# Will this change to a Trainium2 kernel pass its check?

The kernel runs 3 model parts in a row (mamba780, stable3, mt5d) on the 8 cores of one Trainium2 chip. It is written with Tile and Bass and kept as a source tree under src/, which a build step joins into one file. The check builds it, runs it in the instruction-level simulator with the race detector on, and compares the outputs with a reference. The source before the change passes.

## The change

~~~diff
--- a/src/schedule.py
+++ b/src/schedule.py
@@ -32,9 +32,8 @@
         m_load.weights(g, m, ins, at, at.pid)
         s_load.cache(g, s.k, ins["stable3_k_past"], range(1))
         s_vectors = g.stream.vectors("s_vectors", nc.sync, s_load.vectors(s, ins))
-        s_load.cache(g, s.k, ins["stable3_k_past"], range(1, 6))
-        s_load.cache(g, s.k, ins["stable3_k_past"], range(6, 12), (0, 384, 640))
-        s_load.projections(g, s, ins, range(5))
+        s_load.cache(g, s.k, ins["stable3_k_past"], range(1, 12))
+        s_load.projections(g, s, ins)
         switch(g, LOG_EXP)
         at.ready = consts.build(g)
         at.cleared = links.clear(g, m)
@@ -69,7 +68,7 @@
     x.gather(m.y0[:], m.y[:], "R p c -> S p R c")
     nc.gpsimd.dma_start(out=by_core(outs[0][:, :]), in_=m.y0[:])
     with g.section("turn b"):
-        turns.turn("ADADADADADADAD")
+        turns.turn("ADADADADADA")
 def stable(g, m, s, t, at, x, ins, outs, turns):
     nc = g.nc
     with g.section("attention"):
@@ -98,7 +97,8 @@
         scores.rows(g, s, at, 0, scored[0])
         scores.scores(g, s, at, 1)
         scored.append(at.scored)
-        scores.scores(g, s, at, 2)
+        turns.turn("AAA")
+        scores.scores(g, s, at, 2, turns.free)
         softmax.powers(g, s, at, 0)
         scores.rows(g, s, at, 1, scored[1])
         softmax.weights(g, s, at, 0)
--- a/src/stable3/load.py
+++ b/src/stable3/load.py
@@ -8,22 +8,17 @@
         for s in range(2):
             loads.append((p.turn, p.turn[:, i, c.ROT * s:c.ROT * (s + 1)], get(name)[0:1, :].to_broadcast([c.B, c.ROT])))
     return loads
-def projections(g, p, ins, groups):
-    tickets = {}
-    for i in groups:
-        tile, tickets[i] = p.w[i], []
+def projections(g, p, ins):
+    for i, tile in enumerate(p.w):
         for j, name in enumerate(("w_q", "w_k", "w_v")):
             rows = ins["stable3_" + name].rearrange("(p k) c -> p k c", k=c.KT)[:, c.GROUP * i:c.GROUP * (i + 1), :]
-            tickets[i].append(g.stream.load(tile, tile[:, j], rows, run=256))
-    return tickets
-def cache(g, tiles, source, loads=range(2 * c.PAIRS // c.IN_TILE), cuts=(0, c.ROW)):
+            g.stream.load(tile, tile[:, j], rows, run=256)
+def cache(g, tiles, source, loads=range(2 * c.PAIRS // c.IN_TILE)):
     tickets = []
     for first in (c.IN_LOAD * i for i in loads):
         tile, at = tiles[first // c.IN_TILE][:].rearrange("p (m x) -> p m x", x=c.ROW), first % c.IN_TILE
         rows = source[2 * first:2 * (first + c.IN_LOAD)].rearrange("(m q) h (hi lo) e -> (q h hi) m (lo e)", q=2, lo=c.LOW)
-        for a, b in zip(cuts, cuts[1:]):
-            ticket = g.stream.load(tiles[first // c.IN_TILE], tile[:, at:at + c.IN_LOAD, a:b], rows[:, :, a:b])
-        tickets.append(ticket)
+        tickets.append(g.stream.load(tiles[first // c.IN_TILE], tile[:, at:at + c.IN_LOAD, :], rows))
     return tickets
 def head_weights(g, p, ins, pid):
     rows = ins["stable3_w_o"].rearrange("(k p) c -> p k c", p=c.HEAD)
--- a/src/stable3/scores.py
+++ b/src/stable3/scores.py
@@ -1,8 +1,8 @@
 from src.stable3 import config as c
-def scores(g, p, at, n):
+def scores(g, p, at, n, turned=()):
     nc, pe, dve = g.nc, g.pe, g.dve
     banks = g.arena.pairs[n % 2]
-    for ready in at.qb.values():
+    for ready in [*at.qb.values(), *turned]:
         nc.tensor.wait_ge(*ready)
     if n == 1:
         nc.tensor.wait_ge(g.act.sem, at.k_raw)
~~~

## Review

The diff cuts the last three letters of "turn b", puts an "AAA" turn before scores n=2 in the attention section and passes turns.free as extra waits on the tensor engine. What order of calls does src/schedule.py give up to line 80, and which arguments do turns receive there?

~~~text
$ cat -n src/schedule.py | sed -n '1,80p'
1	from types import SimpleNamespace
2	from concourse import mybir
3	import concourse.bass as bass
4	from src.common import consts
5	from src.common.clock import warm
6	from src.common.tables import EXP_TANH, LOG_EXP, switch
7	from src.mamba780 import conv, decay, finish, gate, links, mix
8	from src.mamba780 import load as m_load
9	from src.mamba780 import norm as m_norm
10	from src.mt5d import add_out, cross_attention, forward, own_attention, prepare, source
11	from src.mt5d import load as t_load
12	from src.mt5d import norm as t_norm
13	from src.stable3 import config as sc
14	from src.stable3 import keys, masks, out, project, queries, scores, softmax, values
15	from src.stable3 import load as s_load
16	from src.stable3 import norm as s_norm
17	Engine = mybir.EngineType
18	ORDERED = {Engine.PE, Engine.Activation, Engine.DVE, Engine.Pool}
19	INT32 = mybir.dt.int32
20	def by_core(columns):
21	    return columns.rearrange("t (r c) -> t r c", r=8)
22	def mamba(g, m, s, t, at, x, ins, outs, turns):
23	    nc = g.nc
24	    with g.section("mamba in"):
25	        at.x = g.stream.vectors("m_x", nc.scalar, [(m.x, m.x[:], ins["mamba780_x"][:, :])])
26	        at.early = g.stream.vectors("m_early", nc.scalar, m_load.early(m, ins))
27	        at.rows = g.stream.vectors("rows", nc.scalar, g.vectors.loads)
28	        at.pid = nc.sync.partition_id()
29	        at.late = g.stream.vectors("m_late", nc.sync, m_load.late(m, ins, at.pid))
30	        at.w_pair = g.stream.vectors("m_pair", nc.sync, m_load.pair(m, ins))
31	        m_load.gate(g, m, ins, at)
32	        m_load.weights(g, m, ins, at, at.pid)
33	        s_load.cache(g, s.k, ins["stable3_k_past"], range(1))
34	        s_vectors = g.stream.vectors("s_vectors", nc.sync, s_load.vectors(s, ins))
35	        s_load.cache(g, s.k, ins["stable3_k_past"], range(1, 6))
36	        s_load.cache(g, s.k, ins["stable3_k_past"], range(6, 12), (0, 384, 640))
37	        s_load.projections(g, s, ins, range(5))
38	        switch(g, LOG_EXP)
39	        at.ready = consts.build(g)
40	        at.cleared = links.clear(g, m)
41	        queries.clear(g, s)
42	        masks.masks(g, s, at)
43	        s_norm.constants(g, s, s_vectors)
44	        conv.diagonals(g, m, at, range(3, 5), at.early, 7)
45	        m_norm.norm(g, m, at)
46	        decay.steps(g, m, at)
47	        warm(g, 5, 4)
48	        switch(g, EXP_TANH)
49	        conv.diagonals(g, m, at, range(0, 3), at.late, 6)
50	        at.pair = conv.conv(g, m, at, m.w_pair, at.w_pair, (3, 2), (4, 5))
51	        decay.fade(g, m, at)
52	        at.vectors = g.vectors.turn(g, at.rows, 7)
53	        gate.gate(g, m, at)
54	        links.links(g, m, at)
55	        conv.skips(g, m, at)
56	        at.val = conv.conv(g, m, at, m.w_val, at.w_val, (0, 3), (6, 7))
57	        warm(g, 5, 5)
58	        links.weighted(g, m, at)
59	        warm(g, 5, 3)
60	        mix.mix(g, m, at)
61	        warm(g, 5, 3)
62	        mix.parts(g, m, at)
63	        switch(g, LOG_EXP)
64	    x.deal(m.every[:].bitcast(INT32), m.mine[:].bitcast(INT32), "R p S c -> S p R c")
65	    with g.section("turn a"):
66	        turns.turn("ADADADADADADADAD")
67	    with g.section("mamba out"):
68	        finish.finish(g, m, at)
69	    x.gather(m.y0[:], m.y[:], "R p c -> S p R c")
70	    nc.gpsimd.dma_start(out=by_core(outs[0][:, :]), in_=m.y0[:])
71	    with g.section("turn b"):
72	        turns.turn("ADADADADADADAD")
73	def stable(g, m, s, t, at, x, ins, outs, turns):
74	    nc = g.nc
75	    with g.section("attention"):
76	        own = s_load.residual(g, s, m.y0, nc.gpsimd.partition_id())
77	        s_norm.stats(g, s, at, m.y0)
78	        warm(g, 2, 14, m.y0)
79	        s_norm.norm(g, s, at, m.y0)
80	        warm(g, 2, 6)
~~~

The lines gave turns.turn("ADADADADADADAD") at line 72 in turn b, loads of the cache on lines 33, 35 and 36 and of projections on line 37; the attention order past line 80 was not shown. What stands around scores n=2 in lines 81 to 150, and are turns built there?

~~~text
$ cat -n src/schedule.py | sed -n '81,160p'
81	        project.project(g, s, at)
82	        v_loads = s_load.cache(g, s.v, ins["stable3_v_past"], range(8))
83	        nc.sync.wait_ge(*own)
84	        nc.sync.wait_ge(g.pe.sem, at.h_read)
85	        v_loads += s_load.cache(g, s.v, ins["stable3_v_past"], range(8, 12))
86	        s_load.head_weights(g, s, ins, at.pid)
87	        for names, tiles in ((("w_q", "w_k", "w_v"), (t.wq, t.wk, t.wv)), (("w_ck", "w_cv", "w_cq"), (t.wck, t.wcv, t.wcq))):
88	            t_load.heads(g, ins, at.pid, names, tiles)
89	        s_load.rest_weights(g, s, ins, at.pid)
90	        values.clear(g, s, at)
91	        project.turn(g, s, at)
92	        project.product(g, s, at)
93	        queries.queries(g, s, at)
94	        scores.scores(g, s, at, 0)
95	        scored = [at.scored]
96	        project.spread(g, s, at)
97	        softmax.new_scores(g, s, at)
98	        scores.rows(g, s, at, 0, scored[0])
99	        scores.scores(g, s, at, 1)
100	        scored.append(at.scored)
101	        scores.scores(g, s, at, 2)
102	        softmax.powers(g, s, at, 0)
103	        scores.rows(g, s, at, 1, scored[1])
104	        softmax.weights(g, s, at, 0)
105	        softmax.powers(g, s, at, 1)
106	        scores.rows(g, s, at, 2, at.scored)
107	        softmax.weights(g, s, at, 1)
108	        softmax.powers(g, s, at, 2)
109	        softmax.weights(g, s, at, 2)
110	        nc.sync.wait_ge(g.pe.sem, at.scored)
111	        t_load.rows(g, ins, "mem", t.mem)
112	        values.values(g, s, at, v_loads, 0)
113	        values.values(g, s, at, v_loads, 1)
114	        values.new_weights(g, s, at)
115	        values.values(g, s, at, v_loads, 2)
116	        values.finish(g, s, at)
117	    x.gather(s.every[:, :32 * sc.B].rearrange("p (r h b) -> p r h b", r=8, h=sc.HEADS), s.mix[:], "R p h b -> S p R h b")
118	    src = source.Source(g, t)
119	    with g.section("source"):
120	        prepare.prepare(g, t)
121	        src.turn("ADADAD")
122	    with g.section("head out"):
123	        span = slice(0, sc.HEAD_OUT)
124	        out.add(g, s.y_head, s.x_head, 2, span, out.multiply(g, s, s.wo_head, 2, span))
125	    x.gather(t.x[:], s.y_head[:], "R p c -> S p R c")
126	    with g.section("source keys"):
127	        src.keys(0)
128	        src.keys(1)
129	    return src
130	def decoder(g, s, t, at, x, ins, outs, src):
131	    nc = g.nc
132	    every1, every2 = (e[:].rearrange("p (r t) -> p r t", r=8) for e in (t.every1, t.every2))
133	    with g.section("own attention"):
134	        t_norm.norm(g, t, at, t.x, 0)
135	        nc.sync.wait_ge(g.pe.sem, g.pe.n)
136	        t_load.out_weights(g, ins, "w_o", t.wo)
137	        own_attention.projections(g, t, at)
138	        own_attention.scores(g, t, at)
139	        src.values()
140	        own_attention.mix(g, t, at)
141	    x.gather(every1, t.mix[:], "R p t -> S p R t")
142	    with g.section("clock a"):
143	        warm(g, 7, 13)
144	    mid, tail = slice(0, sc.MID_OUT), slice(sc.MID_OUT, sc.REST_OUT)
145	    with g.section("cross attention"):
146	        halves = add_out.add_out(g, t, at, t.every1, t.wo, t.x, t.x1)
147	        nc.sync.wait_ge(g.pe.sem, at.added)
148	        t_load.out_weights(g, ins, "w_co", t.wco)
149	        for name, tile in (("w_gate", t.wg), ("w_up", t.wu), ("w_down", t.wd)):
150	            t_load.rows(g, ins, name, tile)
151	        t_norm.norm(g, t, at, t.x1, 1, halves)
152	        q = t_norm.project(g, t, at, t.wcq, 3)
153	        t_norm.spread(g, t, at)
154	        t_norm.queries(g, t, at, q, 3)
155	        cross_attention.scores(g, t, at)
156	        done = out.multiply(g, s, s.wo_rest, 2, mid)
157	        cross_attention.softmax(g, t, at)
158	        cross_attention.mix(g, t, at)
159	        out.add(g, s.y_rest, s.x_rest, 2, mid, done)
160	    x.gather(every2, t.cmix[:], "R p t -> S p R t")
~~~

Lines 92 to 109 showed the order product, queries, scores 0, spread, new_scores, rows 0, scores 1, scores 2, powers 0, with keys imported on line 14 and turns passed in as an argument. The change reads turns.free: what does the class in src/stable3/keys.py count as free, in which banks do its turns write, and who evicts them?

~~~text
$ cat -n src/stable3/keys.py | sed -n '1,60p'
1	from src.common.arena import BF16
2	from src.common.clock import warm
3	from src.stable3 import config as c
4	class Keys:
5	    def __init__(self, g, p):
6	        self.g, self.p, self.count, self.free, self.open = g, p, 0, [None, None], None
7	    def turn(self, engines, warm_bank=None):
8	        g = self.g
9	        nc, pe, act, dve = g.nc, g.pe, g.act, g.dve
10	        if self.open is not g.open:
11	            self.open, self.free = g.open, [None, None]
12	        start = self.count // c.TURNS
13	        for letter in engines:
14	            tile, at = self.p.k[self.count // c.TURNS], self.count % c.TURNS
15	            flat = tile[:, 1024 * at:1024 * at + 1024]
16	            side = self.count % 2
17	            ps = g.arena.bank(6 + side, BF16)
18	            if self.free[side]:
19	                nc.tensor.wait_ge(*self.free[side])
20	            for i in range(8):
21	                last = nc.tensor.transpose(ps[:, 128 * i:128 * i + 128], flat[:, 128 * i:128 * i + 128], g.consts.ident[:])
22	            done = pe.up(last)
23	            if warm_bank is not None:
24	                warm(g, warm_bank, 2)
25	            count, engine, copy = (act, nc.scalar, nc.scalar.copy) if letter == "A" else (dve, nc.vector, nc.vector.tensor_copy)
26	            engine.wait_ge(pe.sem, done)
27	            self.free[side] = count.sem, count.up(copy(flat, ps))
28	            self.count += 1
29	        g.finished(g.consts.ident, g.arena.pairs[3], *self.p.k[start:-(-self.count // c.TURNS)])
~~~

In src/stable3/keys.py, lines 17 to 27 put turns in banks 6 and 7, lines 10 to 11 drop free in a new section, and line 27 records one eviction per bank. What do scores, its rows and the k_raw wait in src/stable3/scores.py read and write, in which banks, and on which key tiles?

~~~text
$ cat -n src/stable3/scores.py | sed -n '1,60p'
1	from src.stable3 import config as c
2	def scores(g, p, at, n):
3	    nc, pe, dve = g.nc, g.pe, g.dve
4	    banks = g.arena.pairs[n % 2]
5	    for ready in at.qb.values():
6	        nc.tensor.wait_ge(*ready)
7	    if n == 1:
8	        nc.tensor.wait_ge(g.act.sem, at.k_raw)
9	    elif n == 2:
10	        nc.tensor.wait_ge(dve.sem, at.st[0])
11	    for i in range(c.IN_THIRD):
12	        pair = c.IN_THIRD * n + i
13	        tile, done = p.k[pair // c.IN_TILE], 0
14	        for j, (first, shifts) in enumerate(c.CUTS):
15	            count, chunk, col = len(shifts), 128 * (5 * (pair % c.IN_TILE) + j), 64 * i + 8 * first
16	            last = nc.tensor.matmul(banks[:, col:col + 8 * count], tile[:, chunk:chunk + 128], p.qb[:, done:done + count, :, 2 * pair:2 * pair + 2],
17	                                    start=(i % 8, j) == (0, 0), stop=(i % 8, j) == (7, 4), skip_group_check=True)
18	            done += count
19	    at.scored = pe.up(last)
20	    g.finished(p.qb, *p.k[2 * n:2 * n + 2], banks)
21	def rows(g, p, at, n, scored):
22	    nc, pe, dve = g.nc, g.pe, g.dve
23	    banks = g.arena.pairs[n % 2]
24	    nc.vector.wait_ge(pe.sem, scored)
25	    for quarter in range(4):
26	        quad = slice(32 * quarter, 32 * quarter + 32)
27	        src = banks[quad, :].rearrange("p (i s a l q) -> p q a s i l", s=c.LOW, a=2, l=2, q=2)[:, quarter // 2, quarter % 2]
28	        at.st[n] = dve.up(nc.vector.transpose(p.st[quad, n, :], src))
29	    g.finished(p.st, banks)
~~~

Also open from lines 97 to 109 of src/schedule.py: the softmax calls run beside the moved turn. Which banks, tiles and semaphores does src/stable3/softmax.py read?

~~~text
$ cat -n src/stable3/softmax.py | sed -n '1,60p'
1	from concourse import mybir
2	from src.stable3 import config as c
3	Act, Alu, Axis = mybir.ActivationFunctionType, mybir.AluOpType, mybir.AxisListType
4	def new_scores(g, p, at):
5	    nc, pe, act, dve = g.nc, g.pe, g.act, g.dve
6	    at.mask = dve.up(nc.vector.tensor_scalar(p.mask[:], p.by_side[:].unsqueeze(1).unsqueeze(3).to_broadcast([128, c.LOW, 2, 16]), -c.HIDE, c.HIDE, Alu.mult, Alu.add))
7	    ps = g.arena.bank(6)[:, :c.THIRDS]
8	    nc.tensor.wait_ge(dve.sem, at.s_spread)
9	    done = pe.up(nc.tensor.matmul(ps, p.s_spread[:].rearrange("p q a i l -> p (q a i l)"), p.third[:], start=True, stop=True))
10	    nc.scalar.wait_ge(pe.sem, done)
11	    at.new = act.up(nc.scalar.copy(p.new[:], ps))
12	    g.finished(p.s_spread, p.third, p.new, p.by_side, p.mask, g.arena.pairs[3])
13	def powers(g, p, at, n):
14	    nc, act, dve = g.nc, g.act, g.dve
15	    one = slice(n, n + 1)
16	    nc.vector.wait_ge(dve.sem, max(at.st[n], at.mask))
17	    nc.vector.wait_ge(act.sem, at.new)
18	    top = dve.up(nc.vector.tensor_tensor_reduce(p.st[:, n, :], p.st[:, n, :], p.mask[:].rearrange("p s l i -> p (s l i)"), 1.0, p.new[:, one],
19	                                                Alu.add, Alu.max, p.top[:, one]))
20	    nc.vector.wait_ge(dve.sem, top)
21	    shift = dve.up(nc.vector.tensor_scalar(p.shift_by[:, one], p.top[:, one], -c.SCALE, None, Alu.mult))
22	    nc.scalar.wait_ge(dve.sem, shift)
23	    act.up(nc.scalar.activation(p.e[:, n, :], p.st[:, n, :], Act.Exp, bias=p.shift_by[:, one], scale=c.SCALE, accum_out=p.total[:, one]))
24	    at.powers[n] = act.up(nc.scalar.activation(p.p_new[:, one], p.new[:, one], Act.Exp, bias=p.shift_by[:, one], scale=c.SCALE))
25	    g.finished(p.top, p.st, p.mask, p.shift_by, p.e, p.total, p.p_new, p.new)
26	def weights(g, p, at, n):
27	    nc, act, dve, pool = g.nc, g.act, g.dve, g.pool
28	    one = slice(n, n + 1)
29	    nc.vector.wait_ge(act.sem, at.powers[n])
30	    total = dve.up(nc.vector.tensor_tensor(p.total[:, one], p.total[:, one], p.p_new[:, one], Alu.add))
31	    nc.vector.wait_ge(dve.sem, total)
32	    inverse = dve.up(nc.vector.reciprocal(p.inverse[:, one], p.total[:, one]))
33	    nc.vector.wait_ge(dve.sem, inverse)
34	    scaled = dve.up(nc.vector.tensor_scalar(p.p[:, n, :], p.e[:, n, :], p.inverse[:, one], None, Alu.mult))
35	    at.p_new = dve.up(nc.vector.tensor_tensor(p.p_new[:, one], p.p_new[:, one], p.inverse[:, one], Alu.mult))
36	    nc.vector.wait_ge(dve.sem, scaled)
37	    nc.vector.wait_ge(pool.sem, at.pb_zero)
38	    for quarter in range(4):
39	        quad = slice(32 * quarter, 32 * quarter + 32)
40	        at.pb[n] = dve.up(nc.vector.transpose(p.pb[quad, n, :, :, 2 * quarter:2 * quarter + 2], p.p[quad, n, :].rearrange("p (s x) -> p s x", s=c.LOW)))
41	    g.finished(p.e, p.total, p.p_new, p.inverse, p.p, p.pb)
~~~

In src/stable3/softmax.py, lines 7 to 11 write new scores to bank 6 and let the scalar engine copy them out, the bank that src/stable3/keys.py lines 16 and 17 take for even counts. Where are k_raw and at.new set or waited on, and who else uses banks 6 and 7?

~~~text
$ grep -rnE 'k_raw|at\.new\b|arena\.(bank|pairs)|TURNS|IN_TILE|IN_THIRD|THIRDS =|\.turn\(|Keys\(' src/stable3
src/stable3/norm.py:39:        ps = g.arena.bank(bank)
src/stable3/norm.py:50:    g.finished(y0, p.mean, p.h, p.rstd, p.gain, p.ht, k.ident, g.arena.pairs[0], g.arena.pairs[2], g.arena.pairs[3])
src/stable3/queries.py:14:        ps = g.arena.bank(bank, BF16)[:, :2 * c.HEADS * c.B]
src/stable3/queries.py:25:    g.finished(p.q, p.qb, k.ident, g.arena.pairs[0], g.arena.pairs[2])
src/stable3/config.py:17:THIRDS, IN_THIRD = 3, 16
src/stable3/config.py:21:IN_TILE = 8
src/stable3/config.py:23:TURNS = IN_TILE * ROW // 1024
src/stable3/values.py:17:    ps = g.arena.bank(6)[:c.B, :c.HEADS]
src/stable3/values.py:22:    g.finished(p.p_spread, p.by_pair, p.p_new, p.by_head, p.new_diag, k.ident32, g.arena.pairs[3])
src/stable3/values.py:25:    mix = g.arena.bank(5)[:, :c.HEADS * c.B].rearrange("p (h b) -> p b h", h=c.HEADS)
src/stable3/values.py:27:    for i in range(c.IN_THIRD):
src/stable3/values.py:28:        pair = c.IN_THIRD * n + i
src/stable3/values.py:31:        tile = p.v[pair // c.IN_TILE]
src/stable3/values.py:33:            first, edge = c.ROW * (pair % c.IN_TILE) + c.HEAD * s, (pair % c.IN_LOAD, s) == (c.IN_LOAD - 1, c.LOW - 1)
src/stable3/values.py:38:    g.finished(p.pb, *p.v[2 * n:2 * n + 2], g.arena.pairs[2])
src/stable3/values.py:41:    mix = g.arena.bank(5)[:c.HEAD, :c.HEADS * c.B].rearrange("p (h b) -> p h b", h=c.HEADS)
src/stable3/values.py:48:    g.finished(p.v_new, p.new_diag, p.mix, g.arena.pairs[2])
src/stable3/project.py:11:            last = nc.tensor.matmul(g.arena.bank(2 + i)[:c.B, :c.OWN], p.ht[:, kt, :], tile[:, i, kt % c.GROUP, :],
src/stable3/project.py:14:    g.finished(p.ht, *p.w, *g.arena.pairs[1:3])
src/stable3/project.py:18:    at.k_raw = act.up(nc.scalar.copy(p.k_raw[:].rearrange("p h e -> p (h e)"), g.arena.bank(3)[:c.B, :c.OWN]))
src/stable3/project.py:19:    act.up(nc.scalar.copy(p.v_new[:], g.arena.bank(4)[:c.B, :c.OWN]))
src/stable3/project.py:21:    at.turned = rotate(g, p, nc.vector, dve, g.arena.bank(2)[:c.B, :c.OWN].rearrange("p (h e) -> p h e", h=c.HEADS), p.q[:, :, c.PAD:c.PAD + c.HEAD], 0)
src/stable3/project.py:22:    g.finished(p.q, p.k_raw, p.v_new, p.turn, p.straight, p.swap, *g.arena.pairs[1:3])
src/stable3/project.py:34:    nc.gpsimd.wait_ge(act.sem, at.k_raw)
src/stable3/project.py:35:    turned = rotate(g, p, nc.gpsimd, pool, p.k_raw[:], p.k_new[:], 1)
src/stable3/project.py:39:    g.finished(p.q, p.k_raw, p.k_new, p.turn, p.straight, p.swap, p.product)
src/stable3/plan.py:9:        self.k = [keys.take(f"s_k{i}", [128, c.IN_TILE * c.ROW], BF16) for i in range(c.PAIRS // c.IN_TILE)]
src/stable3/plan.py:10:        self.v = [values.take(f"s_v{i}", [128, c.IN_TILE * c.ROW], BF16) for i in range(c.PAIRS // c.IN_TILE)]
src/stable3/plan.py:20:            ("ht", [128, c.KT, c.B], BF16), ("q", [c.B, c.HEADS, 2 * c.PAD + c.HEAD], BF16), ("k_new", [c.B, c.HEADS, c.HEAD], BF16), ("straight", [c.B, 2, c.HEADS, 2 * c.ROT], F32), ("swap", [c.B, 2, c.HEADS, 2, c.ROT], F32), ("k_raw", [c.B, c.HEADS, c.HEAD], F32),
src/stable3/plan.py:36:            ("pb", [128, c.THIRDS, c.LOW, c.IN_THIRD, 2 * c.HEADS], BF16), ("p_spread", [128, c.THIRDS, 32], F32),
src/stable3/scores.py:4:    banks = g.arena.pairs[n % 2]
src/stable3/scores.py:8:        nc.tensor.wait_ge(g.act.sem, at.k_raw)
src/stable3/scores.py:11:    for i in range(c.IN_THIRD):
src/stable3/scores.py:12:        pair = c.IN_THIRD * n + i
src/stable3/scores.py:13:        tile, done = p.k[pair // c.IN_TILE], 0
src/stable3/scores.py:15:            count, chunk, col = len(shifts), 128 * (5 * (pair % c.IN_TILE) + j), 64 * i + 8 * first
src/stable3/scores.py:23:    banks = g.arena.pairs[n % 2]
src/stable3/load.py:19:def cache(g, tiles, source, loads=range(2 * c.PAIRS // c.IN_TILE), cuts=(0, c.ROW)):
src/stable3/load.py:22:        tile, at = tiles[first // c.IN_TILE][:].rearrange("p (m x) -> p m x", x=c.ROW), first % c.IN_TILE
src/stable3/load.py:25:            ticket = g.stream.load(tiles[first // c.IN_TILE], tile[:, at:at + c.IN_LOAD, a:b], rows[:, :, a:b])
(52 lines in all)
~~~

Set before new_scores, k_raw comes from src/stable3/project.py line 18; the list shows no at.new, as 40 of 52 lines appeared; the other users of pair 3 in that list are norm and values. Where are finished, section, bank, stream load, and the semaphore counts defined?

~~~text
$ grep -rnE 'def (finished|section|bank|load|vectors|up|take|turn|warm)\b|class |pairs =|at\.new\b|Keys\(|def __init__' src
src/stable3/values.py:14:    pairs = p.by_pair[:].rearrange("p i q -> p (i q)").unsqueeze(1).to_broadcast(shape)
src/stable3/project.py:15:def turn(g, p, at):
src/stable3/plan.py:3:class Plan:
src/stable3/plan.py:4:    def __init__(self, r):
src/stable3/plan.py:5:        def take(region, name, shape, dtype):
src/stable3/load.py:3:def vectors(p, ins):
src/stable3/softmax.py:11:    at.new = act.up(nc.scalar.copy(p.new[:], ps))
src/stable3/softmax.py:17:    nc.vector.wait_ge(act.sem, at.new)
src/stable3/keys.py:4:class Keys:
src/stable3/keys.py:5:    def __init__(self, g, p):
src/stable3/keys.py:7:    def turn(self, engines, warm_bank=None):
src/mamba780/plan.py:3:class Plan:
src/mamba780/plan.py:4:    def __init__(self, r):
src/mamba780/plan.py:7:        def take(region, name, shape, dtype):
src/schedule.py:186:    turns = keys.Keys(g, s)
src/common/clock.py:3:def warm(g, bank, count, behind=None):
src/common/section.py:1:class Count:
src/common/section.py:2:    def __init__(self, tc, name):
src/common/section.py:4:    def up(self, instruction):
src/common/section.py:8:class Program:
src/common/section.py:9:    def __init__(self, tc, arena, consts, vectors, stream):
src/common/section.py:13:    def section(self, name):
src/common/section.py:15:    def finished(self, *tensors):
src/common/section.py:19:class Section:
src/common/section.py:20:    def __init__(self, program, name):
src/common/arena.py:5:class Region:
src/common/arena.py:6:    def __init__(self, arena, start, end):
src/common/arena.py:10:    def take(self, name, shape, dtype, owner=None):
src/common/arena.py:21:class Arena:
src/common/arena.py:22:    def __init__(self, nc, stack):
src/common/arena.py:28:        self.pairs = [nc.alloc_psum_tensor(f"pair{i}", [128, 1024], F32) for i in range(4)]
src/common/arena.py:29:    def bank(self, i, dtype=F32):
src/common/stream.py:2:class Stream:
src/common/stream.py:3:    def __init__(self, tc):
src/common/stream.py:10:    def load(self, tensor, out, source, run=None):
src/common/stream.py:23:    def vectors(self, name, engine, loads, *sources):
src/common/consts.py:4:class Consts:
src/common/consts.py:5:    def __init__(self, region):
src/common/consts.py:7:        def take(name, shape, dtype):
src/common/vectors.py:3:class Vectors:
(54 lines in all)
~~~

The printed lines place Count, Program and Section in src/common/section.py, Arena pairs in src/common/arena.py and loads in src/common/stream.py; at.new was printed at softmax lines 11 and 17, with 14 of 54 lines cut. Does finished or section order a bank's next user within one section?

~~~text
$ cat -n src/common/section.py | sed -n '1,60p'
1	class Count:
2	    def __init__(self, tc, name):
3	        self.sem, self.n = tc.alloc_semaphore(name), 0
4	    def up(self, instruction):
5	        instruction.then_inc(self.sem, 1)
6	        self.n += 1
7	        return self.n
8	class Program:
9	    def __init__(self, tc, arena, consts, vectors, stream):
10	        self.tc, self.nc, self.arena, self.consts, self.vectors, self.stream = tc, tc.nc, arena, consts, vectors, stream
11	        self.pe, self.act, self.dve, self.pool = (Count(tc, n) for n in ("pe", "act", "dve", "pool"))
12	        self.open = None
13	    def section(self, name):
14	        return Section(self, name)
15	    def finished(self, *tensors):
16	        for count in (self.pe, self.act, self.dve, self.pool):
17	            if count.n:
18	                self.open.done.setdefault((count.sem, count.n), []).extend(t[:] for t in tensors)
19	class Section:
20	    def __init__(self, program, name):
21	        self.program, self.done = program, {}
22	        self.guard = program.tc.tile_critical(name=name, done=self.done)
23	    def __enter__(self):
24	        p = self.program
25	        for count in (p.pe, p.act, p.dve, p.pool):
26	            count.n = 0
27	        p.open = self
28	        p.stream.enter(self.done)
29	        self.guard.__enter__()
30	        return self
31	    def __exit__(self, *error):
32	        self.program.open = None
33	        return self.guard.__exit__(*error)
~~~

Whether the scalar copy of new scores is awaited by the tensor engine remains to be settled by a complete list. Which lines of src make the tensor engine wait on the scalar engine's semaphore, on act counts, or on values recorded as at.new, and does any fall between new_scores and scores 2?

~~~text
$ grep -rnE 'at\.new\b|tensor\.wait_ge|engine\.wait_ge|def bank|arena\.bank\(6|at\.qb\b' src
src/stable3/norm.py:37:    nc.tensor.wait_ge(dve.sem, at.h)
src/stable3/queries.py:11:    nc.tensor.wait_ge(dve.sem, at.turned)
src/stable3/queries.py:16:            nc.tensor.wait_ge(*free[bank])
src/stable3/queries.py:23:        engine.wait_ge(pe.sem, done)
src/stable3/queries.py:24:        free[bank] = at.qb[letter] = count.sem, count.up(copy(p.qb[:, 2 * i:2 * i + 2].rearrange("p i h b -> p (i h b)"), ps))
src/stable3/values.py:16:    nc.tensor.wait_ge(dve.sem, spread)
src/stable3/values.py:17:    ps = g.arena.bank(6)[:c.B, :c.HEADS]
src/stable3/values.py:26:    nc.tensor.wait_ge(dve.sem, at.pb[n])
src/stable3/values.py:30:            nc.tensor.wait_ge(*tickets[pair // c.IN_LOAD])
src/stable3/values.py:42:    nc.tensor.wait_ge(dve.sem, at.new_diag)
src/stable3/project.py:6:    nc.tensor.wait_ge(dve.sem, at.ht_dve)
src/stable3/project.py:7:    nc.tensor.wait_ge(act.sem, at.ht_act)
src/stable3/project.py:30:    engine.wait_ge(count.sem, crossed)
src/stable3/scores.py:5:    for ready in at.qb.values():
src/stable3/scores.py:6:        nc.tensor.wait_ge(*ready)
src/stable3/scores.py:8:        nc.tensor.wait_ge(g.act.sem, at.k_raw)
src/stable3/scores.py:10:        nc.tensor.wait_ge(dve.sem, at.st[0])
src/stable3/softmax.py:7:    ps = g.arena.bank(6)[:, :c.THIRDS]
src/stable3/softmax.py:8:    nc.tensor.wait_ge(dve.sem, at.s_spread)
src/stable3/softmax.py:11:    at.new = act.up(nc.scalar.copy(p.new[:], ps))
src/stable3/softmax.py:17:    nc.vector.wait_ge(act.sem, at.new)
src/stable3/keys.py:17:            ps = g.arena.bank(6 + side, BF16)
src/stable3/keys.py:19:                nc.tensor.wait_ge(*self.free[side])
src/stable3/keys.py:26:            engine.wait_ge(pe.sem, done)
src/mamba780/mix.py:8:    nc.tensor.wait_ge(dve.sem, at.skip)
src/mamba780/mix.py:9:    nc.tensor.wait_ge(dve.sem, at.vd)
src/mamba780/mix.py:24:    nc.tensor.wait_ge(*at.w_o)
src/mamba780/mix.py:25:    nc.tensor.wait_ge(dve.sem, at.mg)
src/mamba780/mix.py:35:    nc.tensor.wait_ge(act.sem, at.m2)
src/mamba780/norm.py:8:    nc.tensor.wait_ge(pool.sem, at.ready["ident"])
src/mamba780/norm.py:9:    nc.tensor.wait_ge(*at.x)
src/mamba780/norm.py:20:    nc.tensor.wait_ge(pool.sem, at.ready["after32"])
src/mamba780/norm.py:32:    nc.tensor.wait_ge(dve.sem, diag)
src/mamba780/decay.py:7:    nc.tensor.wait_ge(dve.sem, at.xt)
src/mamba780/decay.py:30:    nc.tensor.wait_ge(dve.sem, at.adt_up)
src/mamba780/links.py:14:    nc.tensor.wait_ge(dve.sem, at.pair)
src/mamba780/links.py:25:    nc.tensor.wait_ge(dve.sem, at.val)
src/mamba780/gate.py:8:    nc.tensor.wait_ge(*at.w_z)
src/mamba780/conv.py:8:    nc.tensor.wait_ge(g.pool.sem, at.ready["ident"])
src/mamba780/conv.py:9:    nc.tensor.wait_ge(*ticket)
(67 lines in all)
~~~

The printed lines of Section and finished issue no wait_ge, and in softmax the sole printed wait on at.new is the vector wait at line 17; the list was cut, 40 of 67. Turns in bank 6 therefore may overwrite before the copy. What waits does src/stable3/project.py put on the tensor engine through spread, and does k_raw there come after new_scores?

~~~text
$ cat -n src/stable3/project.py | sed -n '1,60p'
1	from concourse import mybir
2	from src.stable3 import config as c
3	Act, Alu, Axis = mybir.ActivationFunctionType, mybir.AluOpType, mybir.AxisListType
4	def project(g, p, at):
5	    nc, pe, act, dve = g.nc, g.pe, g.act, g.dve
6	    nc.tensor.wait_ge(dve.sem, at.ht_dve)
7	    nc.tensor.wait_ge(act.sem, at.ht_act)
8	    for kt in range(c.KT):
9	        tile = p.w[kt // c.GROUP]
10	        for i in range(3):
11	            last = nc.tensor.matmul(g.arena.bank(2 + i)[:c.B, :c.OWN], p.ht[:, kt, :], tile[:, i, kt % c.GROUP, :],
12	                                    start=kt == 0, stop=kt == c.KT - 1)
13	    at.qkv = pe.up(last)
14	    g.finished(p.ht, *p.w, *g.arena.pairs[1:3])
15	def turn(g, p, at):
16	    nc, pe, act, dve = g.nc, g.pe, g.act, g.dve
17	    nc.scalar.wait_ge(pe.sem, at.qkv)
18	    at.k_raw = act.up(nc.scalar.copy(p.k_raw[:].rearrange("p h e -> p (h e)"), g.arena.bank(3)[:c.B, :c.OWN]))
19	    act.up(nc.scalar.copy(p.v_new[:], g.arena.bank(4)[:c.B, :c.OWN]))
20	    nc.vector.wait_ge(pe.sem, at.qkv)
21	    at.turned = rotate(g, p, nc.vector, dve, g.arena.bank(2)[:c.B, :c.OWN].rearrange("p (h e) -> p h e", h=c.HEADS), p.q[:, :, c.PAD:c.PAD + c.HEAD], 0)
22	    g.finished(p.q, p.k_raw, p.v_new, p.turn, p.straight, p.swap, *g.arena.pairs[1:3])
23	def rotate(g, p, engine, count, source, out, i):
24	    shape = [c.B, c.HEADS, 2 * c.ROT]
25	    count.up(engine.tensor_tensor(p.straight[:, i], source[:, :, :2 * c.ROT], p.turn[:, 0, :].unsqueeze(1).to_broadcast(shape), Alu.mult))
26	    for s in range(2):
27	        sin = p.turn[:, 1, c.ROT * s:c.ROT * (s + 1)].unsqueeze(1).to_broadcast([c.B, c.HEADS, c.ROT])
28	        crossed = count.up(engine.tensor_tensor(p.swap[:, i, :, s, :], source[:, :, c.ROT * (1 - s):c.ROT * (2 - s)], sin, Alu.mult))
29	    count.up(engine.tensor_copy(out[:, :, 2 * c.ROT:], source[:, :, 2 * c.ROT:]))
30	    engine.wait_ge(count.sem, crossed)
31	    return count.up(engine.tensor_tensor(out[:, :, :2 * c.ROT], p.straight[:, i], p.swap[:, i].rearrange("p h s r -> p h (s r)"), Alu.add))
32	def product(g, p, at):
33	    nc, act, dve, pool = g.nc, g.act, g.dve, g.pool
34	    nc.gpsimd.wait_ge(act.sem, at.k_raw)
35	    turned = rotate(g, p, nc.gpsimd, pool, p.k_raw[:], p.k_new[:], 1)
36	    nc.gpsimd.wait_ge(pool.sem, turned)
37	    nc.gpsimd.wait_ge(dve.sem, at.turned)
38	    at.product = pool.up(nc.gpsimd.tensor_tensor(p.product[:], p.q[:, :, c.PAD:c.PAD + c.HEAD], p.k_new[:], Alu.mult))
39	    g.finished(p.q, p.k_raw, p.k_new, p.turn, p.straight, p.swap, p.product)
40	def spread(g, p, at):
41	    nc, dve = g.nc, g.dve
42	    nc.vector.wait_ge(g.pool.sem, at.product)
43	    summed = dve.up(nc.vector.tensor_reduce(p.s_new[:], p.product[:], Axis.X, Alu.add))
44	    nc.vector.wait_ge(dve.sem, summed)
45	    shape = [c.B, 2, 16, 2]
46	    new = p.s_new[:].rearrange("p (a l) -> p a l", a=2).unsqueeze(2).to_broadcast(shape)
47	    for q in range(2):
48	        at.s_spread = dve.up(nc.vector.tensor_tensor(p.s_spread[:, q], p.by_seq[:, q].unsqueeze(1).unsqueeze(3).to_broadcast(shape), new, Alu.mult))
49	    g.finished(p.product, p.s_new, p.s_spread, p.by_seq)
~~~

The diff also joins the split cache loads and loads every projection group without an explicit range, both through g.stream.load, which src/common/stream.py defines at line 10. What queue, tickets and done entries does Stream keep per load, and could fewer loads shift a count that a later wait reads?

~~~text
$ cat -n src/common/stream.py | sed -n '1,60p'
1	DEPTH = 8
2	class Stream:
3	    def __init__(self, tc):
4	        self.tc, self.nc = tc, tc.nc
5	        self.ring = [tc.alloc_semaphore(f"load{i}") for i in range(DEPTH)]
6	        self.counts, self.issued, self.done = [0] * DEPTH, 0, None
7	        self.flight = DEPTH
8	    def enter(self, done):
9	        self.counts, self.done = [0] * DEPTH, done
10	    def load(self, tensor, out, source, run=None):
11	        slot = self.issued % DEPTH
12	        sem = self.ring[slot]
13	        if self.counts[slot]:
14	            self.nc.sync.wait_ge(sem, self.counts[slot])
15	        before = (self.issued - self.flight) % DEPTH
16	        if self.flight < DEPTH and self.counts[before]:
17	            self.nc.sync.wait_ge(self.ring[before], self.counts[before])
18	        self.nc.sync.dma_start(out=out, in_=source, **({"max_dma_last_dim": run} if run else {})).then_inc(sem, 16)
19	        self.issued += 1
20	        self.counts[slot] += 16
21	        self.done[(sem, self.counts[slot])] = [tensor[:]]
22	        return sem, self.counts[slot]
23	    def vectors(self, name, engine, loads, *sources):
24	        sem, count = self.tc.alloc_semaphore(name), 16 * len(loads)
25	        for _, out, source in loads:
26	            engine.dma_start(out=out, in_=source).then_inc(sem, 16)
27	        self.done[(sem, count)] = [t[:] for t in {id(t): t for t in [*sources, *(t for t, _, _ in loads)]}.values()]
28	        return sem, count
~~~

The file src/common/arena.py, whose class Arena was listed at its line 21, holds pair allocation on line 28 and bank on line 29. Does bank(6) with the default type and bank(6, BF16) name the same PSUM bytes, so that the three columns of new scores lie under a transposed turn?

~~~text
$ cat -n src/common/arena.py | sed -n '1,40p'
1	from concourse import mybir
2	from src.common import memory
3	BF16, F32 = mybir.dt.bfloat16, mybir.dt.float32
4	BYTES = {BF16: 2, F32: 4}
5	class Region:
6	    def __init__(self, arena, start, end):
7	        self.arena, self.start, self.end, self.at = arena, start, end, start
8	    def again(self, skip=0):
9	        return Region(self.arena, self.start + skip, self.end)
10	    def take(self, name, shape, dtype, owner=None):
11	        count = BYTES[dtype]
12	        for n in shape[1:]:
13	            count *= n
14	        at = (self.at + 31) // 32 * 32
15	        assert at + count <= self.end, f"{name}: {at + count - self.end} bytes too many"
16	        self.at = at + count
17	        tensor = self.arena.nc.alloc_sbuf_tensor_at(name, list(shape), dtype, offset=self.arena.base + at)
18	        if owner is not None:
19	            owner.append(tensor)
20	        return tensor
21	class Arena:
22	    def __init__(self, nc, stack):
23	        self.nc = nc
24	        slab = stack.enter_context(nc.sbuf_tensor("arena", [128, memory.SIZE], mybir.dt.uint8))
25	        self.base = nc.lookup_mloc(slab).addr
26	        for name, (start, end) in memory.SPANS.items():
27	            setattr(self, name, Region(self, start, end))
28	        self.pairs = [nc.alloc_psum_tensor(f"pair{i}", [128, 1024], F32) for i in range(4)]
29	    def bank(self, i, dtype=F32):
30	        span = self.pairs[i // 2][:, 512 * (i % 2):512 * (i % 2) + 512]
31	        return span if dtype is F32 else span.bitcast(dtype)
~~~

Banks of both types come from one span, so new scores and a turn share bank 6. Stream lines show slot counts travelling with each ticket, and project's tensor waits precede new_scores. Two points stay open: the length of p.w and the loads' slot counts as run. Does the race detector report the unordered scalar read and tensor write of bank 6?

## Verdict

1. The change cuts "turn b" to 11 letters, puts "AAA" between scores 1 and scores 2 in attention, and merges cache loads.
2. Old guard: the turns ended in "turn b", a section before new_scores used bank 6.
3. New: keys.py lines 10-11 empty free in the new section. Turn a has 16 letters and turn b 11, so the counts are 27, 28, 29: banks 7, 6, 7 (line 17). Count 28 meets free[0] None and waits for no earlier eviction (line 18).
4. Bank 6: softmax.py line 9 writes new scores there, and line 11 copies them on the scalar engine. arena.py lines 30-31 give the same bytes to both types. The tensor engine runs only scores 1 and count 27 in between; scores.py lines 5-8 wait for qb and k_raw, counted in queries and project.turn before at.new. at.st[0] is waited on after the turn and its vector chain does not pass at.new. finished (section.py 15-18) issues no wait itself. So count 28's write is unordered with the copy: the hazard should fire, though scores 1 likely gives it time.
5. Key tiles: scores 2 waits for both free entries, covering counts 28 and 29; 27 precedes 29 on the scalar engine. Closed.
6. Cycle: the scalar copy of new scores needs only the earlier matmul, and turn copies need earlier transposes. Closed on the lines read.
7. Loads: tickets carry their own slot count (stream.py 20-22). The length of p.w was not read: open, but light.

Forecast: data race.

## The check

~~~text
tile_stack_mamba780_stable3_mt5d.py: 43 modules, 1545 lines
E   concourse.bass_interp.WorkerRaceCondition: Worker process crashed during simulation: 1 (exit code 1), 2 (exit code 1), 3 (exit code 1), 4 (exit code 1), 5 (exit code 1), 6 (exit code 1), 7 (exit code 1), 8 (exit code 1)
E   Worker 1 raised bass_rust.PsumBankConflict: PSUM bank conflict (core 0): PE WRITE(pair3) and the earlier Activation READ(pair3) both use PSUM bank 6, partitions 0-31, and nothing orders them: the earlier instruction is Activation instruction #70 and engine PE is only synchronized with Activation instructions through #69. Two engines may not access one 2048-byte PSUM bank within the same 32-partition quadrant at the same time, reads included and whether or not their bytes overlap (here partitions 0-127 on Activation and 0-127 on PE): the bank is one single-ported RAM per partition and the hardware does not arbitrate. On trn2 the NEFF runs to completion and NRT reports TRAINIUM_NC_ERROR_TYPE_PSUM_COLLISION (NRT_EXEC_COMPLETED_WITH_ERR, code 1004), a colliding read can return corrupted data and a colliding Activation or DVE write is mostly dropped; measured for every pairing of a PE write, an Activation read or write and a DVE read or write in one block, clean across quadrants and across banks. Order the two with a semaphore wait, or put them on different banks. (neuron-cc's schedul
E   Prior Instruction I-1527 : ACT TensorCopy wait:S[pe]>=71 out=[dt.float32@timed_kernel/s_new_195_set:[[3, 128], [1, 3]]] in=[dt.float32@pair3_set:[[1024, 128], [1, 3]]]  update:S[act]++1 layer=timed_kernel
E   Current Instruction I-1626 :  PE Matmult out=[dt.bfloat16@pair3_set:[[2048, 128], [1, 128]]] in=[dt.bfloat16@timed_kernel/ident_94_set:[[128, 128], [1, 128]], dt.bfloat16@timed_kernel/s_k5_160_set+3072:[[5120, 128], [1, 128]]] start_tensor_calc=True stop_tensor_calc=True is_transpose=True tile_size=(128, 128) tile_position=(0, 0)  layer=timed_kernel
E   Prior READ AP: PhysicalAccessPattern(ap=[[1024, 128], [1, 3]], offset=0, dtype=dt.float32, dynamic_ap_info=None, memref='pair3', memsetref='pair3_set', shape_register=None, bass_ap=None)
E   Current WRITE AP: PhysicalAccessPattern(ap=[[2048, 128], [1, 128]], offset=0, dtype=dt.bfloat16, dynamic_ap_info=None, memref='pair3', memsetref='pair3_set', shape_register=None, bass_ap=None)
E   Prior Instruction Traceback:
E     File "test_sim_stack_mamba780_stable3_mt5d.py", line 1161, in test_tile_stack_mamba780_stable3_mt5d
E       _rtest()
E     File "test_sim_stack_mamba780_stable3_mt5d.py", line 867, in test_tile_stack_mamba780_stable3_mt5d
E       _ret = tile_stack_mamba780_stable3_mt5d_kernel(tc, ins, outs)
E     File "src/main.py:33, in tile_stack_mamba780_stable3_mt5d_kernel
E       schedule__run(g, m, s, t, common_exchange__Exchange(cc), ins, outs)
E     File "src/schedule.py:188, in schedule__run
E       src = schedule__stable(g, m, s, t, at, x, ins, outs, turns)
E     File "src/schedule.py:96, in schedule__stable
E       stable3_softmax__new_scores(g, s, at)
E     File "src/stable3/softmax.py:11, in stable3_softmax__new_scores
E       at.new = act.up(nc.scalar.copy(p.new[:], ps))
E   Current Instruction Traceback:
E     File "test_sim_stack_mamba780_stable3_mt5d.py", line 1161, in test_tile_stack_mamba780_stable3_mt5d
E       _rtest()
E     File "test_sim_stack_mamba780_stable3_mt5d.py", line 867, in test_tile_stack_mamba780_stable3_mt5d
E       _ret = tile_stack_mamba780_stable3_mt5d_kernel(tc, ins, outs)
E     File "src/main.py:33, in tile_stack_mamba780_stable3_mt5d_kernel
E       schedule__run(g, m, s, t, common_exchange__Exchange(cc), ins, outs)
E     File "src/schedule.py:188, in schedule__run
E       src = schedule__stable(g, m, s, t, at, x, ins, outs, turns)
E     File "src/schedule.py:100, in schedule__stable
E       turns.turn("AAA")
E     File "src/stable3/keys.py:21, in turn
E       last = nc.tensor.transpose(ps[:, 128 * i:128 * i + 128], flat[:, 128 * i:128 * i + 128], g.consts.ident[:])
E   (The other workers' errors are in this exception's `raised`, and on stderr.)
1 failed
~~~

## Finding the cause

The detector did report it: the transpose at keys.py line 21, reading s_k5, meets the scalar copy at softmax.py line 11 in bank 6 with PE synchronised with Activation through #69 and the copy being #70. Printed earlier, norm also finishes pair 3. Which banks does src/stable3/norm.py use, and who evicts them before the turns?

~~~text
$ cat -n src/stable3/norm.py | sed -n '20,60p'
20	    square = dve.up(nc.vector.tensor_tensor(p.mean2[:], p.mean[:], p.mean[:], Alu.mult))
21	    nc.vector.wait_ge(act.sem, squares)
22	    var = dve.up(nc.vector.scalar_tensor_tensor(p.var[:], p.sq[:, 0:1], 2.0, p.sq[:, 1:2], Alu.mult, Alu.add))
23	    nc.vector.wait_ge(dve.sem, var)
24	    var = dve.up(nc.vector.scalar_tensor_tensor(p.var[:], p.var[:], 1.0 / c.D, p.mean2[:], Alu.mult, Alu.subtract))
25	    nc.scalar.wait_ge(dve.sem, var)
26	    log = act.up(nc.scalar.activation(p.log[:], p.var[:], Act.Ln, bias=k.eps6[:]))
27	    nc.scalar.wait_ge(act.sem, log)
28	    at.rstd = act.up(nc.scalar.activation(p.rstd[:], p.log[:], Act.Exp, scale=-0.5))
29	    g.finished(y0, p.sums, p.weights, p.mean, p.h, p.sq, p.var, p.mean2, p.log, p.rstd, k.eps6)
30	PARTS = ((0, "D", range(0, 5)), (1, "A", range(5, 10)), (5, "D", range(10, 15)), (7, "A", range(15, 18)), (6, "D", range(18, c.KT)))
31	def norm(g, p, at, y0):
32	    nc, k, pe, act, dve = g.nc, g.consts, g.pe, g.act, g.dve
33	    x = y0[:].rearrange("p r c -> p (r c)")
34	    nc.vector.wait_ge(act.sem, at.rstd)
35	    for out, cols in ((slice(0, c.INNER), slice(0, c.INNER)), (slice(c.INNER, c.D), slice(0, c.REPEAT))):
36	        at.h = dve.up(nc.vector.tensor_scalar(p.h[:, out], x[:, cols], p.mean[:], p.rstd[:], Alu.add, Alu.mult))
37	    nc.tensor.wait_ge(dve.sem, at.h)
38	    for bank, letter, tiles in PARTS:
39	        ps = g.arena.bank(bank)
40	        for i, kt in enumerate(tiles):
41	            turned = nc.tensor.matmul(ps[:, c.B * i:c.B * i + c.B], p.h[:, kt::c.KT], k.ident[:, 32:], start=True, stop=True)
42	        at.h_read = pe.up(turned)
43	        (nc.scalar if letter == "A" else nc.vector).wait_ge(pe.sem, at.h_read)
44	        for i, kt in enumerate(tiles):
45	            src, gain, bias = ps[:, c.B * i:c.B * i + c.B], p.gain[:, 0, kt:kt + 1], p.gain[:, 1, kt:kt + 1]
46	            if letter == "A":
47	                at.ht_act = act.up(nc.scalar.activation(p.ht[:, kt, :], src, Act.Identity, scale=gain, bias=bias))
48	            else:
49	                at.ht_dve = dve.up(nc.vector.tensor_scalar(p.ht[:, kt, :], src, gain, bias, Alu.mult, Alu.add))
50	    g.finished(y0, p.mean, p.h, p.rstd, p.gain, p.ht, k.ident, g.arena.pairs[0], g.arena.pairs[2], g.arena.pairs[3])
~~~

A wait for at.new needs a place ahead of the turn that fills bank 6. Which lines of src/schedule.py surround turns.turn("AAA"), and is at.new already set by the call order there?

~~~text
$ cat -n src/schedule.py | sed -n '88,112p'
88	        s_load.rest_weights(g, s, ins, at.pid)
89	        values.clear(g, s, at)
90	        project.turn(g, s, at)
91	        project.product(g, s, at)
92	        queries.queries(g, s, at)
93	        scores.scores(g, s, at, 0)
94	        scored = [at.scored]
95	        project.spread(g, s, at)
96	        softmax.new_scores(g, s, at)
97	        scores.rows(g, s, at, 0, scored[0])
98	        scores.scores(g, s, at, 1)
99	        scored.append(at.scored)
100	        turns.turn("AAA")
101	        scores.scores(g, s, at, 2, turns.free)
102	        softmax.powers(g, s, at, 0)
103	        scores.rows(g, s, at, 1, scored[1])
104	        softmax.weights(g, s, at, 0)
105	        softmax.powers(g, s, at, 1)
106	        scores.rows(g, s, at, 2, at.scored)
107	        softmax.weights(g, s, at, 1)
108	        softmax.powers(g, s, at, 2)
109	        softmax.weights(g, s, at, 2)
110	        nc.sync.wait_ge(g.pe.sem, at.scored)
111	        t_load.rows(g, ins, "mem", t.mem)
112	        values.values(g, s, at, v_loads, 0)
~~~

Norm fills banks 7 and 6 (PARTS on line 30, matmul on line 41), and project lines 6 and 7 await the evictions on both engines, so those uses are closed. Lines 96 and 100 show that at.new is set before the turn. Does one tensor wait for at.new ahead of line 100 remove the conflict, and does the rest then pass?

The check names a PSUM bank conflict in bank 6: the tensor engine's transpose at keys.py line 21, on s_k5, against the scalar copy of new scores at softmax.py line 11, Activation instruction #70 with the tensor engine synchronised through #69. Line 100 of schedule.py, turns.turn("AAA"), set it off. The earlier turns number 16 and 11, so the moved ones have counts 27, 28 and 29 and use banks 7, 6 and 7. A new section empties free (keys.py lines 10 and 11), so count 28 waits for nothing before it writes bank 6. Between the matmul at softmax.py line 9 and this transpose, scores 1 waits for qb and k_raw, both counted before at.new, hence nothing holds the tensor engine until the copy has read bank 6.

~~~diff
--- a/src/schedule.py
+++ b/src/schedule.py
@@ -97,6 +97,7 @@
         scores.rows(g, s, at, 0, scored[0])
         scores.scores(g, s, at, 1)
         scored.append(at.scored)
+        nc.tensor.wait_ge(g.act.sem, at.new)
         turns.turn("AAA")
         scores.scores(g, s, at, 2, turns.free)
         softmax.powers(g, s, at, 0)
~~~

The kernel likely passes: the wait on at.new orders the copy out of bank 6 before every moved transpose, and the awaited copy depends on a matmul that already stands earlier on the tensor engine, so no cycle arises. The merged loads, whose tile count was not read, remain a small doubt.

~~~text
tile_stack_mamba780_stable3_mt5d.py: 43 modules, 1546 lines
Relative error of output 0 in the simulator: 3.768e-03
Relative error of output 1 in the simulator: 4.823e-03
Relative error of output 2 in the simulator: 7.775e-03
1 passed
~~~

## Why

The change runs turns.turn("AAA") inside the attention section, after softmax.new_scores. The earlier turns hold 16 and 11 letters, so the moved counts are 27, 28 and 29, and keys.py line 17 sends count 28 to bank 6. Lines 10 and 11 empty free in a new section, so that count's transpose waits for no earlier eviction. The scalar copy at softmax.py line 11 reads bank 6, and scores 1 waits on qb and k_raw, both counted before at.new. The failed run names this copy as Activation #70, with PE synchronized through #69. With one tensor wait on at.new added before the turn, the kernel passed. In this kernel, bank 6 failed when the moved turn followed new_scores without a tensor wait on at.new, and held with that wait or with all turns in earlier sections.

Read before the verdict: src/schedule.py:1-80, src/schedule.py:81-160, src/stable3/keys.py:1-60, src/stable3/scores.py:1-60, src/stable3/softmax.py:1-60, src/common/section.py:1-60, src/stable3/project.py:1-60, src/common/stream.py:1-60, src/common/arena.py:1-40.
